# Will this change to a Trainium2 kernel pass its check?

The kernel runs 3 model parts in a row (falcon, hunyuan, whisper) on the 8 cores of one Trainium2 chip. It is written with Tile and Bass and kept as a source tree under src/, which a build step joins into one file. The check builds it, runs it in the instruction-level simulator with the race detector on, and compares the outputs with a reference. The source before the change passes.

## The change

~~~diff
--- a/src/common/layout.py
+++ b/src/common/layout.py
@@ -46,7 +46,7 @@
     se=(0, 1, 2, 0, 1, 5), s=(0, 1), st=(2, 4), row=(7,), pv=(6,),
     xot=(1, 2), mxt=(3,), acc=(0, 1, 2),
     cacc=(0, 1), cs=(3, 4, 7, 3, 0, 1, 4, 7), css=(2,), ctp=(5,), cpv=(6,), m2t=(2,), coacc=(0, 1, 7),
-    mean=(3,), var=(4,), gps=(5, 6, 5), bps=(7,), xps=(6, 7),
+    mean=(3,), var=(4,), gps=(6, 7, 6), bps=(5,), xps=(6, 7),
     up=(0, 1, 2, 3, 4, 5), dn=(0, 1, 2, 3, 4, 0, 1, 2, 3, 4, 0, 1, 2, 3, 4, 0, 1, 0),
 )
 WHISPER = dict(memT=R1, w_up=R0, w_down=R2, w_coO=R0 + 22528, w_coC=R0 + 25088)
--- a/src/hunyuan/ahead.py
+++ b/src/hunyuan/ahead.py
@@ -91,7 +91,7 @@
         k.stream.section("text", [plan_text(k)])
     last, ops = f.stored[2][1], {}
     for name, size, emit, free in (
-        ("small", 0.6, small, [f.down_pe[3, 2]]), ("text", 1.2, text, []), ("w_o", 4.0, w_o, []),
+        ("small", 0.6, small, [f.down_pe[3, 2]]), ("text", 2.6, text, []), ("w_o", 4.0, w_o, []),
         ("own_rows", 0.3, lambda: load_own_rows(k, k.nc.sync), [settled]),
         ("w_cq", 4.0, w_cq, [*turned, f.down_pe[3, 0]]),
     ):
--- a/src/hunyuan/plan.py
+++ b/src/hunyuan/plan.py
@@ -95,24 +95,22 @@
     turn_mix2(k, 0, 5)
     cross_values(k, 2, pt[2])
     pt.append(cross_turn(k, 3, p[3]))
+    part345 = k.keep("part345", [128, 33])
+    mod_matvec(k, wm345, k.cols, part345[:])
+    k.exchange.broadcast(k.m345[:], part345[:], repeat="R p t -> S p R t")
     accs = [k.bank("coacc", [128, 4, OWN], F32) for _ in range(3)]
     co_part(k, accs, 0, 5)
     cross_values(k, 3, pt[3])
     turn_mix2(k, 5, 8)
-    part345 = k.keep("part345", [128, 33])
-    mod_matvec(k, wm345, k.cols, part345[:])
-    k.exchange.broadcast(k.m345[:], part345[:], repeat="R p t -> S p R t")
     co_part(k, accs, 5, 8)
     turn_mix2(k, 8, KT)
     warm_pe(k, 1, 4)
+    mod_finish(k, k.m345[:, :, 0:2 * KT], k.modT[:, KT:3 * KT], k.vecT[:, KT:3 * KT])
+    prepare_up(k, 0, 3)
     co_part(k, accs, 8, KT)
-    mod_finish(k, k.m345[:, :, 2 * KT:3 * KT], k.modT[:, 3 * KT:4 * KT], k.vecT[:, 3 * KT:4 * KT])
-    split_gate(k)
 def ffn_up(k, load_next):
     nc = k.nc
     centre(k)
-    for g in (0, 4, 8):
-        gate_rows(k, g)
     for k0, k1 in ((0, 3), (3, KT)):
         k.exchange.broadcast(k.cAll[0][:, :, k0:k1, :], k.cT[:, 0, k0:k1, :], repeat="R p m t -> S p R m t")
     deviation(k)
@@ -122,8 +120,11 @@
     k.stream.after_arrival("w_down", k.wdn.loads(), k.rall[:])
     nc.scalar.preload_act_table(ACTF.Gelu_apprx_tanh)
     alloc_ffn(k)
-    mod_finish(k, k.m345[:, :, 0:2 * KT], k.modT[:, KT:3 * KT], k.vecT[:, KT:3 * KT])
-    prepare_up(k, 0, KT)
+    prepare_up(k, 3, KT)
+    mod_finish(k, k.m345[:, :, 2 * KT:3 * KT], k.modT[:, 3 * KT:4 * KT], k.vecT[:, 3 * KT:4 * KT])
+    split_gate(k)
+    for g in (0, 4, 8):
+        gate_rows(k, g)
     own_gate(k)
     load_next()
     up_first(k, {4: lambda: residual_rows(k)})
--- a/src/whisper/loads.py
+++ b/src/whisper/loads.py
@@ -27,6 +27,7 @@
     k.stream.section("whisper", [vectors(k), w_qkv, mem(0) + k.w_ck.loads(), mem(1, 2)])
 def load_rest(k):
     k.stream.section("whisper_rest", k.rest)
+    k.first += [tile[:] for tile in (k.w_oO, *k.mem[1:])]
 def vectors(k):
     rows = [
         ("rowsA", D, ("g_a", "b_a")), ("rowsB", D, ("g_c", "b_c", "g_m", "b_m")),
~~~

## Review

The diff gives gps banks 6, 7, 6 and bps bank 5 in src/common/layout.py, moves mod_finish, prepare_up, split_gate and gate_rows in plan.py, and appends to k.first. Which banks does every PSUM name in that table hold?

~~~text
$ cat -n src/common/layout.py | sed -n '1,75p'
1	KB = 1024
2	END = 207 * KB + 512
3	SHARED = (209920, END)
4	FALCON = dict(
5	    w_up0=0, w_up1=16 * KB,
6	    x_late=0,
7	    h_in=16 * KB,
8	    w_o=32 * KB,
9	    mix_in=48 * KB,
10	    outbuf=32 * KB,
11	    own=76 * KB,
12	    h2=64 * KB,
13	    x2=80 * KB,
14	    mix_src=88 * KB,
15	    x=92 * KB, xn=100 * KB, h=108 * KB, w_qkv=124 * KB, v=148 * KB, ka=153 * KB, qa=161 * KB, pt=169 * KB,
16	    mix=181 * KB, junk=182 * KB,
17	    w_up2=92 * KB, w_up3=108 * KB, w_down1=124 * KB, w_down2=140 * KB, recv=156 * KB, part=168 * KB,
18	    rest=181 * KB,
19	)
20	FALCON_KEPT = [(189 * KB, SHARED[0])]
21	FALCON_BANKS = dict(acc=(0, 1), s0=(2,), s1=(3,), st=(4,), pv=(6, 7))
22	R4 = 0
23	R0 = R4 + 24640
24	R5 = R0 + 32768
25	E1 = R5 + 13824
26	R2 = E1 + 21440
27	R1 = R2 + 34144
28	R3 = R1 + 30976
29	E2 = R3 + 16896
30	E3 = E2 + 23904
31	HUNYUAN = dict(
32	    wmod01=R2, bm01r=R2 + 11264, wqkv=R2 + 16896, bqkvr=R2 + 28512, cond=R2 + 29568, hrows=R2 + 29920,
33	    bqkv=R2 - 1056, sq=R2 - 1568, ss=R2 - 1184, hT=R2, zn=R2 + 30048, wmod2=R3, z=R3 + 5632,
34	    w_o=R1, w_cq=R0, w_co=R2, qT=R4, kT=R4 + 3072, V=R4 + 6144, pt=R4 + 8288, mix=R4 + 22112,
35	    memx=R0 + 8128, wckv=R5 + 8192,
36	    wmod345=R0, p=R4, cpt=R4 + 4096, mix2=R4 + 7168, mix2T=R4 + 9984, q2=R4 + 12096, x2b=R4 + 13632, csq=R4 + 15744,
37	    qc=R5, cT=R5 + 3072, x2rows=R5 + 5184, rall=R5 + 8000, x2tok=R5 + 11072, cAll=R3,
38	    w_up=R1, part=R1 + 16896, w_down=R0, gate=R0 + 16896, hid=R0 + 22528,
39	    t4=R4, o=R4 + 5632, xb=R4 + 7168, u3=R4 + 17856, recv=R2, outg=R2 + 16896,
40	)
41	EARLY = [(E1, R2 - 1568), (E2, E3)]
42	HUNYUAN_KEPT = [(E3, SHARED[0])]
43	HUNYUAN_BANKS = dict(
44	    condT=(5,), modps=(6, 7, 3), b01ps=(5,), bqkvps=(6,), turnh=(4,), turnv=(0,),
45	    tp=(4, 5, 6, 7),
46	    se=(0, 1, 2, 0, 1, 5), s=(0, 1), st=(2, 4), row=(7,), pv=(6,),
47	    xot=(1, 2), mxt=(3,), acc=(0, 1, 2),
48	    cacc=(0, 1), cs=(3, 4, 7, 3, 0, 1, 4, 7), css=(2,), ctp=(5,), cpv=(6,), m2t=(2,), coacc=(0, 1, 7),
49	    mean=(3,), var=(4,), gps=(5, 6, 5), bps=(7,), xps=(6, 7),
50	    up=(0, 1, 2, 3, 4, 5), dn=(0, 1, 2, 3, 4, 0, 1, 2, 3, 4, 0, 1, 2, 3, 4, 0, 1, 0),
51	)
52	WHISPER = dict(memT=R1, w_up=R0, w_down=R2, w_coO=R0 + 22528, w_coC=R0 + 25088)
53	WHISPER_EARLY = [(E1, R2), (E2, E3), (R4 + 9280, R4 + 17856)]
54	WHISPER_BESIDE = [(R3, E2), (R1 + 15360, R1 + 16896), (R5, R5 + 11072), (R4 + 17856, R0), (R0 + 31744, R5),
55	                  (R1 + 25344, R3), (R0 + 16896, R0 + 22528)]
56	WHISPER_BEHIND = [(R1 + 16896, R1 + 25344), (R0 + 26368, R0 + 31744), (R0 + 12800, R0 + 16896), (R4, R4 + 9280),
57	                  (R2 + 12800, R2 + 16896), (R2 + 19712, R1)]
58	WHISPER_KEPT = WHISPER_BESIDE + WHISPER_BEHIND
59	WHISPER_BANKS = dict(
60	    lnA=(5,), hT=(7, 5), b_qkv=(2,), xres=(3,), qk=(6,), v=(7,),
61	    qkT=(5,), qkcT=(7,), s=(6, 5, 7), sPT=(6,), smix=(5,),
62	    memT=(0, 1), kv=(2, 3, 4), kv_late=(6, 7),
63	    x=(5, 6), gram=(7,),
64	    cqrows=(0,), cqgb=(5,), cq=(7,), cqT=(7,), cqcT=(5,),
65	    cs=(0, 3), PT=(0, 3, 1, 4), norm=(0,), co=(2,), coc=(5,),
66	    upgb=(4,), x2t=(7,), up=(0, 1, 2, 3, 4), dn=(7, 5, 0), ln3=(6,), red=(4,),
67	)
68	def _apart(what, spans):
69	    spans = sorted(spans)
70	    for (_, end), (start, _) in zip(spans, spans[1:]):
71	        assert end <= start, (what, end, start)
72	def _of(places, **sizes):
73	    return [(places[key], places[key] + size) for key, size in sizes.items()]
74	def check():
75	    for kept in (FALCON_KEPT, HUNYUAN_KEPT + EARLY, WHISPER_KEPT + WHISPER_EARLY):
~~~

The table gives gps banks 5 and 6 and bps bank 7 before the change; afterwards gps shares 6 and 7 with xps, cpv and coacc, and bps shares 5 with up and ctp. In src/hunyuan/plan.py, named by the diff, in what order do the phases stand up to line 80?

~~~text
$ cat -n src/hunyuan/plan.py | sed -n '1,80p'
1	from src.common.base import ACTF, ALU, BF, F32, block
2	from src.common.evacuate import spread
3	from src.common.exchange import Block
4	from src.common.handover import Rows
5	from src.common.weights import Weight, rows_apart
6	from src.hunyuan.attention import self_attention
7	from src.hunyuan.config import D, E, H, HALF, HID, HT, KT, M_TXT, NT, OWN, SL
8	from src.hunyuan.context import warm_pe
9	from src.hunyuan.cross import (
10	    alloc_cross, co_part, cq_group, cq_norm, cross_scores, cross_turn, cross_values, text_share, turn_mix2,
11	)
12	from src.hunyuan.ffn import alloc_ffn, prepare_up, up_first, up_second
13	from src.hunyuan.mod import mod_finish, mod_matvec, plan_wmod
14	from src.hunyuan.norm2 import centre, deviation, gate_rows, own_gate, residual_rows, split_gate
15	from src.hunyuan.oproj import o_group, residual_base, square, turn_mix
16	from src.hunyuan.qkv import plan_wqkv
17	from src.hunyuan.vectors import plan_early_vectors, turn_vectors
18	def plan_first(k):
19	    k.wm01, plan_m01 = plan_wmod(k, "wmod01", 0, 22 * 128, pieces=2)
20	    vectors = plan_early_vectors(k)
21	    plan = [vectors[0:2], plan_m01[0:1], plan_m01[1:2], plan_m01[2:], vectors[2:], plan_wqkv(k)]
22	    return 3.0, lambda: k.stream.section("hunyuan", plan)
23	def take_rows(k, outbuf, stored):
24	    k.x = [outbuf[t // 2].view(D, 4 * (t % 2), 4) for t in range(NT)]
25	    k.x_stored = stored
26	def to_self_attention(k):
27	    nc = k.nc
28	    k.Kall = k.keep("Kall", [128, 8, 2, M_TXT], BF, "early")
29	    k.Vall = k.keep("Vall", [128, 8, 2, 2, E + 1], BF, "early")
30	    k.mixg = [k.keep(f"mixg{hf}", [HALF, 8, SL], BF, "early") for hf in range(2)]
31	    k.m2, k.m345 = (k.keep(f"mall{n}", [128, 8, n]) for n in (11, 33))
32	    k.exchange.open(Block([k.m2, k.Kall, k.Vall, *k.mixg], 5))
33	    k.cols = [block(j) for j in range(33)]
34	    part2 = k.keep("part2", [128, 11])
35	    def second():
36	        mod_matvec(k, k.wm2, k.cols[0:KT], part2[:])
37	        k.exchange.broadcast(k.m2[:], part2[:], repeat="R p t -> S p R t")
38	        text_share(k)
39	    self_attention(k, second, lambda: turn_vectors(k))
40	def load_w_co(k, store):
41	    k.stream.after_arrival("w_co", [], k.mixg[1][:])
42	    store()
43	    k.wco = square(k, "w_co", rows_apart)
44	    k.stream.section("w_co", [k.wco.loads()])
45	def to_x1(k):
46	    nc = k.nc
47	    nc.scalar.preload_act_table_set("natural_log_exp_and_others")
48	    k.xpT = k.keep("xpT", [128, KT, OWN])
49	    k.x1T = k.keep("x1T", [128, KT, OWN], F32, "early")
50	    k.x1b = k.keep("x1b", [128, KT, OWN], BF, "early")
51	    k.mixT = k.keep("mixT", [128, KT, OWN], BF, "early")
52	    k.u = k.ring("u", [128, 4, OWN], F32, 2, "early")
53	    mod_finish(k, k.m2[:], k.modT[:, 0:KT], k.vecT[:, 0:KT])
54	    residual_base(k)
55	    turn_mix(k, 0)
56	    warm_pe(k, 3, 7)
57	    turn_mix(k, 1)
58	    for g in range(0, KT, 4):
59	        o_group(k, g)
60	def to_x2(k):
61	    nc = k.nc
62	    k.rstd = k.keep("rstd", [128, OWN])
63	    k.qc = k.at("qc", [E, H, OWN], BF)
64	    k.cT = k.at("cT", [128, 2, KT, HALF], BF)
65	    k.x2rows = k.at("x2rows", [OWN, D], BF)
66	    k.rall = k.at("rall", [128, 8, OWN], F32)
67	    k.x2tok = k.at("x2tok", [128, NT, SL], BF)
68	    k.cAll = [k.at("cAll", [128, 8, KT, HALF], BF, plus=8448 * hf) for hf in range(2)]
69	    k.exchange.open(Block([k.m345, *k.cAll, k.rall, k.x2tok], 6))
70	    k.x2T = k.xpT
71	    alloc_cross(k)
72	    q2 = [cq_group(k, 0)]
73	    b0 = k.vcol["b_co"]
74	    nc.vector.tensor_tensor(k.x1T[:], k.x1T[:], spread(k.vecT[:, b0:b0 + KT], OWN), ALU.add)
75	    q2.append(cq_group(k, 1))
76	    cq_norm(k, 0, q2[0])
77	    q2.append(cq_group(k, 2))
78	    cq_norm(k, 1, q2[1])
79	    p, pt = [cross_scores(k, 0)], []
80	    q2.append(cq_group(k, 3))
~~~

The diff moves calls to split_gate, gate_rows, prepare_up, mod_finish and mod_matvec; those to centre, deviation and own_gate stay as unchanged lines beside them. In which files and lines of src/ are these defined, and where are the tiles gps, bps, xps, m345 and part345 used?

~~~text
$ grep -rnE 'def (split_gate|gate_rows|prepare_up|mod_finish|mod_matvec|centre|deviation|own_gate|co_part|turn_mix2|alloc_ffn|up_first|warm_pe|broadcast|bank|keep|after_arrival)\b|"(gps|bps|xps|coacc)"|m345|part345|\bk\.first\b' src
src/hunyuan/cross.py:118:def turn_mix2(k, m0, m1):
src/hunyuan/cross.py:125:def co_part(k, accs, k0, k1):
src/hunyuan/norm2.py:9:def centre(k):
src/hunyuan/norm2.py:18:def deviation(k):
src/hunyuan/norm2.py:24:def split_gate(k):
src/hunyuan/norm2.py:30:def gate_rows(k, g):
src/hunyuan/norm2.py:33:    ps = k.bank("gps", [128, 4, 128], F32)
src/hunyuan/norm2.py:38:def own_gate(k):
src/hunyuan/norm2.py:51:        tp = k.bank("xps", [128, 8, 128], BF)
src/hunyuan/plan.py:31:    k.m2, k.m345 = (k.keep(f"mall{n}", [128, 8, n]) for n in (11, 33))
src/hunyuan/plan.py:69:    k.exchange.open(Block([k.m345, *k.cAll, k.rall, k.x2tok], 6))
src/hunyuan/plan.py:84:    wm345, plan_m345 = plan_wmod(k, "wmod345", 33 * 128, 33 * 128)
src/hunyuan/plan.py:86:    k.stream.after_arrival("wm345", [*plan_m345, *k.wup.loads()], k.Vall[:])
src/hunyuan/plan.py:98:    accs = [k.bank("coacc", [128, 4, OWN], F32) for _ in range(3)]
src/hunyuan/plan.py:102:    part345 = k.keep("part345", [128, 33])
src/hunyuan/plan.py:103:    mod_matvec(k, wm345, k.cols, part345[:])
src/hunyuan/plan.py:104:    k.exchange.broadcast(k.m345[:], part345[:], repeat="R p t -> S p R t")
src/hunyuan/plan.py:109:    mod_finish(k, k.m345[:, :, 2 * KT:3 * KT], k.modT[:, 3 * KT:4 * KT], k.vecT[:, 3 * KT:4 * KT])
src/hunyuan/plan.py:125:    mod_finish(k, k.m345[:, :, 0:2 * KT], k.modT[:, KT:3 * KT], k.vecT[:, KT:3 * KT])
src/hunyuan/mod.py:51:def mod_matvec(k, pieces, cols, part):
src/hunyuan/mod.py:54:def mod_finish(k, every, dst, bias):
src/hunyuan/ffn.py:7:def alloc_ffn(k):
src/hunyuan/ffn.py:13:def prepare_up(k, k0, k1):
src/hunyuan/ffn.py:18:        k.bps = k.bank("bps", [128, HT, 2], F32)
src/hunyuan/ffn.py:36:def up_first(k, meanwhile):
src/hunyuan/context.py:13:def warm_pe(k, n, b):
src/whisper/mlp.py:107:    for ap in k.first:
src/whisper/plan.py:41:    k.first += [t[:] for t in shared if t is not k.OUT]
src/whisper/loads.py:26:    k.first += [load.tile[:] for load in [*w_qkv, *k.w_ck.loads(), *k.w_cq.loads(), *k.w_cv.loads()]]
src/common/arena.py:15:    def bank(self, name, shape, dtype, bank):
src/common/arena.py:52:    def keep(self, name, shape, dtype, frame=None):
src/common/arena.py:62:    def bank(self, key, shape, dtype, at=None, name=None):
src/common/stream.py:34:    def after_arrival(self, name, loads, ap):
src/common/exchange.py:52:    def broadcast(self, out, src, group=None, alone=False, **pattern):
src/common/context.py:30:    def keep(self, name, shape, dtype=F32, frame=None):
~~~

The order in to_x2 is printed up to line 80; gps is allocated at norm2.py line 33, bps at ffn.py line 18, coacc at plan.py line 98, m345 is an exchange target. What comes in the rest of plan.py, between wm345's load and up_second?

~~~text
$ cat -n src/hunyuan/plan.py | sed -n '80,145p'
80	    q2.append(cq_group(k, 3))
81	    cq_norm(k, 2, q2[2])
82	    p.append(cross_scores(k, 1))
83	    pt.append(cross_turn(k, 0, p[0]))
84	    wm345, plan_m345 = plan_wmod(k, "wmod345", 33 * 128, 33 * 128)
85	    k.wup = Weight(k, "w_up", rows_apart(k.ins["w_up"]), KT, HID, 3)
86	    k.stream.after_arrival("wm345", [*plan_m345, *k.wup.loads()], k.Vall[:])
87	    p.append(cross_scores(k, 2))
88	    cross_values(k, 0, pt[0])
89	    cq_norm(k, 3, q2[3])
90	    pt.append(cross_turn(k, 1, p[1]))
91	    p.append(cross_scores(k, 3))
92	    cross_values(k, 1, pt[1])
93	    pt.append(cross_turn(k, 2, p[2]))
94	    warm_pe(k, 2, 2)
95	    turn_mix2(k, 0, 5)
96	    cross_values(k, 2, pt[2])
97	    pt.append(cross_turn(k, 3, p[3]))
98	    accs = [k.bank("coacc", [128, 4, OWN], F32) for _ in range(3)]
99	    co_part(k, accs, 0, 5)
100	    cross_values(k, 3, pt[3])
101	    turn_mix2(k, 5, 8)
102	    part345 = k.keep("part345", [128, 33])
103	    mod_matvec(k, wm345, k.cols, part345[:])
104	    k.exchange.broadcast(k.m345[:], part345[:], repeat="R p t -> S p R t")
105	    co_part(k, accs, 5, 8)
106	    turn_mix2(k, 8, KT)
107	    warm_pe(k, 1, 4)
108	    co_part(k, accs, 8, KT)
109	    mod_finish(k, k.m345[:, :, 2 * KT:3 * KT], k.modT[:, 3 * KT:4 * KT], k.vecT[:, 3 * KT:4 * KT])
110	    split_gate(k)
111	def ffn_up(k, load_next):
112	    nc = k.nc
113	    centre(k)
114	    for g in (0, 4, 8):
115	        gate_rows(k, g)
116	    for k0, k1 in ((0, 3), (3, KT)):
117	        k.exchange.broadcast(k.cAll[0][:, :, k0:k1, :], k.cT[:, 0, k0:k1, :], repeat="R p m t -> S p R m t")
118	    deviation(k)
119	    k.exchange.broadcast(k.rall[:], k.rstd[:], repeat="R p t -> S p R t")
120	    k.exchange.broadcast(k.cAll[1][:], k.cT[:, 1, :, :], repeat="R p m t -> S p R m t")
121	    k.wdn = Weight(k, "w_down", rows_apart(k.ins["w_down"]), HT, D, 2)
122	    k.stream.after_arrival("w_down", k.wdn.loads(), k.rall[:])
123	    nc.scalar.preload_act_table(ACTF.Gelu_apprx_tanh)
124	    alloc_ffn(k)
125	    mod_finish(k, k.m345[:, :, 0:2 * KT], k.modT[:, KT:3 * KT], k.vecT[:, KT:3 * KT])
126	    prepare_up(k, 0, KT)
127	    own_gate(k)
128	    load_next()
129	    up_first(k, {4: lambda: residual_rows(k)})
130	    for ht in range(HT):
131	        up_second(k, ht)
132	def down_tiles(k):
133	    k.recv = [k.at("recv", [128, 8, SL], BF, plus=2816 * i) for i in range(NT)]
134	    k.outg = [Rows(k.at("outg", [128, 8, SL], BF, plus=2816 * i)) for i in range(NT)]
135	    return [*k.recv, *k.outg]
~~~

The grep pointed to ffn.py lines 7 to 36 for alloc_ffn, prepare_up, bps and up_first. Which memory and banks does prepare_up read and write, does it depend on alloc_ffn, and where is bps consumed?

~~~text
$ cat -n src/hunyuan/ffn.py | sed -n '1,75p'
1	from src.common.base import ALU, AXX, BF, ENG, F32, block
2	from src.common.evacuate import ACT, copy, gelu, hi_lo
3	from src.common.ordering import scoped
4	from src.common.tensor import accumulate
5	from src.common.topology import arms
6	from src.hunyuan.config import D, HALF, HT, KT, NT, SL
7	def alloc_ffn(k):
8	    k.hid = k.at("hid", [128, HT, NT, 128], BF)
9	    k.u3 = k.ring("u3", [128, 8, HALF], F32, 3)
10	    k.t4 = k.ring("t4", [128, 4, SL], F32, 2)
11	    k.o = k.ring("o", [128, SL], BF, NT)
12	@scoped
13	def prepare_up(k, k0, k1):
14	    nc = k.nc
15	    if k0 == 0:
16	        s3 = k.s3 = k.keep("s3", [128, KT, 2], BF)
17	        hi_lo(nc, s3[:, :, 0], s3[:, :, 1], k.modT[:, KT:2 * KT])
18	        k.bps = k.bank("bps", [128, HT, 2], F32)
19	        k.bup = k.keep("bup", [128, HT])
20	    for kt in range(k0, k1):
21	        w, s, last = k.wup.row(kt), k.s3[:, kt, :], kt == KT - 1
22	        accumulate(nc, [(k.bps[:, ht, :], w[:, block(ht)], s, ht == 0 and kt == 0, last) for ht in range(HT)])
23	        nc.vector.tensor_scalar(k.wup.row(kt), k.wup.row(kt), k.modT[:, 2 * KT + kt:2 * KT + kt + 1], None, ALU.mult)
24	    if k1 == KT:
25	        nc.vector.tensor_reduce(k.bup[:], k.bps[:], AXX, ALU.add)
26	        nc.vector.tensor_tensor(k.bup[:], k.bup[:], k.vecT[:, k.vcol["b_up"]:k.vcol["b_up"] + HT], ALU.add)
27	def up_matmul(k, up, hf, ht, kts=None):
28	    k.wup.stationary(k.nc, up[:], lambda kt: k.cAll[hf][:, :, kt, :], block(ht), kts)
29	def up_finish(k, up, hf, ht):
30	    nc = k.nc
31	    u = k.u3.next()
32	    nc.vector.tensor_tensor(u[:], up[:], k.rall[:, :, HALF * hf:HALF * hf + HALF], ALU.mult)
33	    dst = k.hid[:, ht, 3 * hf:3 * hf + 3, :].rearrange("p i (r j) -> p r i j", r=8)
34	    gelu(nc, dst, u[:].rearrange("p r (i j) -> p r i j", j=16), k.bup[:, ht:ht + 1])
35	@scoped
36	def up_first(k, meanwhile):
37	    ups = [k.bank("up", [128, 8, HALF], F32) for ht in range(HT)]
38	    for kt in range(KT):
39	        for ht in range(HT):
40	            up_matmul(k, ups[ht], 0, ht, [kt])
41	        if kt in meanwhile:
42	            meanwhile[kt]()
43	    for ht in range(HT):
44	        up_finish(k, ups[ht], 0, ht)
45	@scoped
46	def up_second(k, ht):
47	    up = k.bank("up", [128, 8, HALF], F32)
48	    up_matmul(k, up, 1, ht)
49	    up_finish(k, up, 1, ht)
50	class Down:
51	    def __init__(self, k):
52	        self.k, self.parts = k, {}
53	        self.units = {f"D{tt}{c}": (lambda tt=tt, c=c: self.chunk(tt, c)) for tt in range(NT) for c in range(3)}
54	    def chunk(self, tt, c):
55	        k, nc = self.k, self.k.nc
56	        if c == 0:
57	            at = ("part", 2816 * tt) if tt < 3 else ("recv", 2816 * (tt - 3))
58	            self.parts[tt] = k.at(at[0], [128, D], BF, "part", plus=at[1])
59	        part, cols = self.parts[tt], slice(512 * c, min(512 * c + 512, D))
60	        d = k.bank("dn", [128, 512], F32)[:, 0:cols.stop - cols.start]
61	        k.wdn.moving(nc, d, lambda ht: k.hid[:, ht, tt, :], cols)
62	        def out():
63	            copy(nc, ACT, part[:, cols], d)
64	            if cols.stop == D:
65	                how = dict(rearrange="R p (S n) -> S p R n", sizes={"n": SL})
66	                k.exchange.broadcast(k.recv[tt][:], part[:], "down", **how)
67	        return out
68	    def tile(self, tt):
69	        with self.k.nc.named_scope(f"down_tile{tt}"):
70	            for c in range(3):
71	                self.chunk(tt, c)()
72	    def finish(self, tt):
73	        k, nc = self.k, self.k.nc
74	        with nc.named_scope(f"down_finish{tt}"):
75	            r, o, t4 = k.recv[tt], k.o.next(), k.t4.next()
~~~

The grep pointed to norm2.py lines 9 to 51 for centre, deviation, split_gate, gate_rows, own_gate and xps. On which engines do these run and which of their tiles lie between the old and the new place of the gate work?

~~~text
$ cat -n src/hunyuan/norm2.py | sed -n '1,70p'
1	import concourse.bass as bass
2	from src.common.base import ALU, BF, F32
3	from src.common.evacuate import ACT, copy, hi_lo, spread
4	from src.common.norms import rsqrt_act
5	from src.common.ordering import scoped
6	from src.common.tensor import chain, turn
7	from src.hunyuan.config import D, HALF, KT, OWN, SL
8	@scoped
9	def centre(k):
10	    nc = k.nc
11	    mean = k.bank("mean", [128, OWN], F32)
12	    chain(nc, mean[:], [(k.ones[:, 0:128], k.x2b[:, m, :]) for m in range(KT)])
13	    for hf in range(2):
14	        ts = slice(HALF * hf, HALF * hf + HALF)
15	        total = mean[:, ts].unsqueeze(1).to_broadcast([128, KT, HALF])
16	        nc.vector.scalar_tensor_tensor(k.cT[:, hf, :, :], total, -1.0 / D, k.x2T[:, :, ts], ALU.mult, ALU.add)
17	@scoped
18	def deviation(k):
19	    nc = k.nc
20	    nc.vector.tensor_tensor(k.csq[:], k.cT[:], k.cT[:], ALU.mult)
21	    var = k.bank("var", [128, OWN], F32)
22	    chain(nc, var[:], [(k.ones[:, 0:128], k.csq[:, :, m, :]) for m in range(KT)])
23	    rsqrt_act(nc, k.rstd[:], var[:], 1.0 / D, k.eps)
24	def split_gate(k):
25	    nc = k.nc
26	    k.gate = k.at("gate", [128, D], F32)
27	    k.m5 = k.keep("m5", [128, KT, 2], BF)
28	    hi_lo(nc, k.m5[:, :, 0], k.m5[:, :, 1], k.modT[:, 3 * KT:4 * KT])
29	@scoped
30	def gate_rows(k, g):
31	    nc = k.nc
32	    n = min(4, KT - g)
33	    ps = k.bank("gps", [128, 4, 128], F32)
34	    for i in range(n):
35	        chain(nc, ps[:, i, :], [(k.m5[:, g + i, j:j + 1].to_broadcast([128, 128]), k.ident[:]) for j in range(2)])
36	    copy(nc, ACT, k.gate[:, 128 * g:128 * (g + n)], ps[:, 0:n, :].rearrange("p a b -> p (a b)"))
37	@scoped
38	def own_gate(k):
39	    pid = k.core.on(k.nc.scalar)
40	    k.gsl = k.keep("gsl", [128, SL])
41	    copy(k.nc, ACT, k.gsl[:], k.gate[:, bass.ds(pid * SL, SL)])
42	@scoped
43	def residual_rows(k):
44	    nc = k.nc
45	    gb = k.keep("gb5", [128, KT])
46	    b0 = k.vcol["b_down"]
47	    nc.vector.tensor_tensor(gb[:], k.modT[:, 3 * KT:4 * KT], k.vecT[:, b0:b0 + KT], ALU.mult)
48	    xb = k.at("xb", [128, KT, OWN], BF)
49	    nc.vector.tensor_tensor(xb[:], k.x2T[:], spread(gb[:], OWN), ALU.add)
50	    for m0, m1 in ((0, 6), (6, KT)):
51	        tp = k.bank("xps", [128, 8, 128], BF)
52	        turn(nc, [(tp[0:OWN, m - m0, :], xb[:, m, :]) for m in range(m0, m1)], k.ident)
53	        copy(nc, ACT, k.x2rows[:, 128 * m0:128 * m1], tp[0:OWN, 0:m1 - m0, :].rearrange("p a b -> p (a b)"))
54	    k.exchange.broadcast(k.x2tok[:], k.x2rows[:], rearrange="R (t j) (S n) -> S (R j) t n", sizes={"j": 16, "n": SL})
~~~

The grep pointed to cross.py lines 118 and 125 for turn_mix2 and co_part. How does co_part use the three coacc accumulators, when is each one closed, and which other banks do the cross helpers take?

~~~text
$ cat -n src/hunyuan/cross.py | sed -n '75,150p'
75	@scoped
76	def cq_norm(k, g, q2):
77	    nc = k.nc
78	    hs = slice(4 * g, 4 * g + 4)
79	    ss = k.bank("css", [OWN, 4], F32)
80	    for i in range(4):
81	        nc.tensor.matmul(ss[:, i:i + 1], q2[:, i, :], k.ones[0:E, 0:1], start=True, stop=True)
82	    rsqrt_act(nc, k.rq[:, hs], ss[:], 1.0 / E, k.eps)
83	@scoped
84	def cross_scores(k, g):
85	    nc = k.nc
86	    neg = k.cneg.next()
87	    sc = []
88	    for i in range(0, 4, 2):
89	        s = k.csps.next()
90	        for j in range(2):
91	            h = 4 * g + i + j
92	            nc.tensor.matmul(s[:, j, :], k.qc[0:E, h, :], k.Kall[0:E, h // 2, h % 2, :], start=True, stop=True)
93	        row_max(nc, neg[:, i:i + 2], s[:], negate=True)
94	        sc.append(s)
95	    nc.vector.tensor_tensor(neg[:], neg[:], k.rq[:, 4 * g:4 * g + 4], ALU.mult)
96	    p = k.p.next()
97	    for i in range(4):
98	        h = 4 * g + i
99	        exp_rows(nc, p[:, i, :], sc[i // 2][:, i % 2, :], neg[:, i:i + 1], k.rq[:, h:h + 1])
100	    return p
101	@scoped
102	def cross_turn(k, g, p):
103	    nc = k.nc
104	    tp = k.bank("ctp", [128, 8, OWN], BF)
105	    turn(nc, [(tp[:, 2 * i + j, :], p[:, i, block(j)]) for i in range(4) for j in range(2)], k.ident)
106	    pt = k.cpt.next()
107	    copy(nc, DVE, pt[:], tp[:])
108	    return pt
109	@scoped
110	def cross_values(k, g, pt):
111	    nc = k.nc
112	    pv = k.bank("cpv", [OWN, 4, E + 1], F32)
113	    for i in range(4):
114	        h = 4 * g + i
115	        chain(nc, pv[:, i, :], [(pt[:, 2 * i + j, :], k.Vall[:, h // 2, j, h % 2, :]) for j in range(2)])
116	    divide_by_sums(nc, k.mix2[:, 4 * g:4 * g + 4, :], pv, k.crec.next()[:])
117	@scoped
118	def turn_mix2(k, m0, m1):
119	    nc = k.nc
120	    m2 = k.mix2[:].rearrange("p h e -> p (h e)")
121	    tp = k.bank("m2t", [128, 8, OWN], BF)
122	    turn(nc, [(tp[:, m - m0, :], m2[:, block(m)]) for m in range(m0, m1)], k.ident)
123	    copy(nc, DVE, k.mix2T[:, m0:m1, :], tp[:, 0:m1 - m0, :])
124	@scoped
125	def co_part(k, accs, k0, k1):
126	    for g in range(0, KT, 4):
127	        n = min(4, KT - g)
128	        slots = []
129	        for mm in range(n):
130	            for kt in range(k0, k1):
131	                w, opens = k.wco.row(kt)[:, block(g + mm)], mm == 0 and kt == 0
132	                slots.append((accs[g // 4][:, mm, :], w, k.mix2T[:, kt, :], opens, kt == KT - 1))
133	        accumulate(k.nc, slots)
134	        if k1 == KT:
135	            co_finish(k, accs[g // 4], g, n)
136	def co_finish(k, acc, g, n):
137	    nc = k.nc
138	    nc.vector.tensor_tensor(k.x2T[:, g:g + n, :], acc[:, 0:n, :], k.x1T[:, g:g + n, :], ALU.add)
139	    copy(nc, ACT, k.x2b[:, g:g + n, :], k.x2T[:, g:g + n, :])
~~~

In ffn.py bps opens once, at kt 0 and ht 0, and is reduced when k1 is KT; norm2.py and cross.py lines 98 to 139 put nothing else in bank 5 between the halves. The hazards left include exchange counts for m345, tile release, and k.first. What do the exchange waits and broadcast counts do?

~~~text
$ cat -n src/common/exchange.py | sed -n '1,80p'
1	from concourse import bass
2	from contextlib import ExitStack
3	from typing import NamedTuple, Sequence
4	from src.common.base import CHIP, NC
5	from src.common.topology import address_of, arms, mask_of, reaching
6	class Block(NamedTuple):
7	    tiles: list
8	    slots: int
9	class Move(NamedTuple):
10	    lanes: Sequence
11	    pieces: list
12	    @staticmethod
13	    def of(lanes, src, to):
14	        return Move(lanes, [(src, to)])
15	def arrivals(plan, rank):
16	    moves = [move for sender in range(NC) for move in plan(sender)]
17	    return sum(len(m.lanes) for m in moves if any(to == rank for _, dsts in m.pieces for to, _ in dsts))
18	class Group:
19	    def __init__(self, slot):
20	        self.slot, self.due, self.sources = slot, dict.fromkeys(range(NC), 0), {r: [] for r in range(NC)}
21	    def sent(self, rank, count, aps):
22	        self.due[rank] += count
23	        self.sources[rank] += aps
24	class Exchange:
25	    def __init__(self, tc, stack):
26	        self.tc, self.nc = tc, tc.nc
27	        self.cc = self.block = None
28	        stack.push(self._leave)
29	    def _leave(self, failed, *_):
30	        if failed is None:
31	            self.close()
32	    def open(self, block):
33	        self.close()
34	        self.block = ExitStack()
35	        opened = self.tc.collective(replica_groups=CHIP, sems=block.slots, shared_outs=[t[:] for t in block.tiles])
36	        self.cc = self.block.enter_context(opened)
37	        self.slots, self.groups = list(self.cc.sems), {}
38	    def close(self):
39	        if self.block is not None:
40	            for name in self.groups:
41	                self.settle(name)
42	            self.block.close()
43	        self.block = None
44	    def slot(self):
45	        return self.slots.pop(0)
46	    def _group(self, name):
47	        if name is None:
48	            return None, {}
49	        if name not in self.groups:
50	            self.groups[name] = Group(self.slot())
51	        return self.groups[name], dict(local_sem=self.groups[name].slot)
52	    def broadcast(self, out, src, group=None, alone=False, **pattern):
53	        slot = self.slot()
54	        group, local = self._group(group)
55	        count = self.cc.remote_dma_broadcast_einops(out, src, remote_sem=slot, **pattern, **local)
56	        for rank in range(NC) if group else ():
57	            group.sent(rank, self.nc.gpsimd.remote_dma_broadcast_local_sem_inc, [src])
58	        self.cc.wait_inc(slot, count, acquire=[out], block_collective=alone)
59	    def send(self, slot, plan, group=None, then=None, engines=()):
60	        group, local = self._group(group)
61	        seen = set()
62	        for arm, rank in arms(self.tc, *engines):
63	            taken, moves, sources = 0, [], []
64	            for lanes, pieces in plan(rank):
65	                mask = mask_of(lanes)
66	                assert not mask & taken, (rank, lanes)
67	                taken |= mask
68	                aimed = []
69	                for src, dsts in pieces:
70	                    to = [(dst, address_of(arm, core, lanes)) for core, dst in dsts]
71	                    aimed.append(([src], [bass.Dst(dst, rid=pa.rid, pnc=pa.pnc, write_sem=slot.sem) for dst, pa in to]))
72	                    sources.append(src)
73	                if len(aimed) == 1:
74	                    moves.append(bass.RemoteDMATransfer(dma_engine_mask=mask, srcs=aimed[0][0], dsts=aimed[0][1]))
75	                else:
76	                    how = dict(pieces=aimed, alu_op=bass.HOSTGEN_ALU_COPY)
77	                    moves.append(bass.RemoteDMATransfer(dma_engine_mask=mask, **how))
78	            if moves:
79	                self.cc.remote_dma_fused(moves, **local)
80	            if rank not in seen and group:
~~~

The grep pointed to whisper/mlp.py line 107, where k.first is walked, and the diff appends w_oO and mem tiles to it in load_rest. What is done with each access pattern in k.first, on which engine and at what moment?

~~~text
$ cat -n src/whisper/mlp.py | sed -n '70,135p'
70	    spread_matmul(1)
71	    spread_copy(1)
72	    up(3)
73	    center(1)
74	    activate(0)
75	    up(4)
76	    activate(1)
77	    for m in (2, 3, 4):
78	        center(m)
79	        activate(m)
80	    down(k, dn)
81	def down(k, dn):
82	    nc = k.nc
83	    k.y3 = k.keep("y3", [128, NK, T], BF)
84	    parts = ((0, 5), (5, 8), (8, 10))
85	    def add(b, m):
86	        lo, hi = parts[b]
87	        row, hid = k.w_down.row(m), k.hid[:, m, :]
88	        slots = [(dn[b][:, j - lo, :], row[:, j::NK], hid, m == 0 and j == lo, m == NM - 1) for j in range(lo, hi)]
89	        return accumulate(nc, slots)
90	    for m in range(NM - 1):
91	        for b in range(3):
92	            add(b, m)
93	    outs = [(k.y3, k.y3[:, lo:hi, :], dn[b][:]) for b, (lo, hi) in enumerate(parts)]
94	    last = [(lambda b=b: add(b, NM - 1), dn[b], (DVE, ACT, DVE)[b], *outs[b]) for b in range(3)]
95	    k.drain.run("down", [k.hid, k.w_down.chunks[0][0]], last)
96	def exchange_partials(k):
97	    src = k.y3[:].rearrange("p j t -> p (j t)")
98	    k.exchange.broadcast(k.Y3[:], src, "local", rearrange="R (S s) f -> S (R s) f", sizes=dict(s=16))
99	def reduce_columns(k):
100	    nc = k.nc
101	    ps = k.bank("red", [T, CW], F32)
102	    for j in range(NK):
103	        nc.tensor.matmul(ps[:, j::NK], lhsT=k.Y3[:, T * j : T * j + T], rhs=k.every16[:], start=True, stop=True)
104	    k.yc = k.keep("yc", [T, CW], BF)
105	    nc.vector.tensor_tensor(out=k.yc[:], in0=ps[:], in1=k.res3[:], op=ALU.add)
106	def settle_exit(k):
107	    for ap in k.first:
108	        hold(k.nc.sync, ap)
109	def gather_output(k):
110	    nc = k.nc
111	    own = copy(nc, DVE, k.OUT[:, 0, :], k.yc[:])
112	    no_order(k.tc, own, k.mark["cleared"], "ordered through rstd")
113	    k.OUT.to_rank0(k.exchange, k.yc[:])
114	    settle_exit(k)
115	    for queue, first in ((nc.scalar, 4), (nc.sync, 0)):
116	        k.OUT.store(queue, k.out[:, CW * first : CW * (first + 4)], first, 4)
~~~

The diff's last hunk is in src/whisper/loads.py, in load_rest. Where are k.rest, w_oO, mem and k.first made, and are the added tiles allocated and loaded when load_rest runs?

~~~text
$ cat -n src/whisper/loads.py | sed -n '1,60p'
1	from src.common.base import BF, NC
2	from src.common.stream import Load
3	from src.common.vectors import rows_load, side_by_side
4	from src.common.weights import Weight, rows_along
5	from src.whisper.config import CW, D, NF, NK, NM, UP
6	def weight(k, name, cols, per=None, n=NK, **how):
7	    return Weight(k, name, rows_along(k.ins[name][:, :], n), n, cols, per, **how)
8	def load_first(k):
9	    ins, early = k.ins, "early"
10	    k.w_qkv = [weight(k, "w_" + n, CW, frame=early) for n in "qkv"]
11	    k.w_ck = weight(k, "w_ck", 320, 5, frame=early)
12	    k.mem = [k.ahead(f"mem{f}", [128, D], BF) for f in range(NF)]
13	    k.w_cv = weight(k, "w_cv", 320, 5, frame=early)
14	    k.w_oO = k.ahead("w_oO", [128, NC, CW], BF)
15	    k.w_oC = k.ahead("w_oC", [128, 2, CW], BF)
16	    k.w_cq = weight(k, "w_cq", CW, frame=early)
17	    memr = ins["mem"][:, :].rearrange("(f p) d -> p f d", p=128)
18	    wo = ins["w_o"][:, :].rearrange("(i r) c -> r i c", r=320)
19	    mid = ins["w_o"][:, :].rearrange("(i r) c -> i r c", r=320)[:, 128:192].rearrange("i (s q) c -> i s (q c)", q=2)
20	    def mem(*fs):
21	        return [Load(k.mem[f], [(k.mem[f][:], memr[:, f])]) for f in fs]
22	    w_o = [Load(k.w_oO, [(k.w_oO[:, 0::2], wo[0:128]), (k.w_oO[:, 1::2], wo[192:320])])]
23	    w_o += [Load(k.w_oC, [(k.w_oC[:].rearrange("p q c -> p (q c)"), mid)])]
24	    w_qkv = [w.load(0) for w in k.w_qkv]
25	    k.rest = [mem(3, 4), w_o + mem(5), k.w_cq.loads() + k.w_cv.loads()]
26	    k.first += [load.tile[:] for load in [*w_qkv, *k.w_ck.loads(), *k.w_cq.loads(), *k.w_cv.loads()]]
27	    k.stream.section("whisper", [vectors(k), w_qkv, mem(0) + k.w_ck.loads(), mem(1, 2)])
28	def load_rest(k):
29	    k.stream.section("whisper_rest", k.rest)
30	def vectors(k):
31	    rows = [
32	        ("rowsA", D, ("g_a", "b_a")), ("rowsB", D, ("g_c", "b_c", "g_m", "b_m")),
33	        ("rowsO", CW, ("b_o", "b_co", "b_down")), ("b_ck", 320, ("b_ck",)), ("b_cv", 320, ("b_cv",)),
34	        ("b_cq", CW, ("b_cq",)), ("b_up", UP, ("b_up",)),
35	    ]
36	    loads = []
37	    for name, width, inputs in rows:
38	        tile = k.ahead(name, [len(inputs), width], BF)
39	        setattr(k, name, tile)
40	        loads.append(rows_load(k, tile, inputs))
41	    k.b_qkv = k.ahead("b_qkv", [1, 3 * CW], BF)
42	    return loads + [side_by_side(k, k.b_qkv, ("b_q", "b_k", "b_v"), CW)]
43	def late_weights(k):
44	    k.w_coO = k.at("w_coO", [128, NC, CW], BF)
45	    k.w_coC = k.at("w_coC", [64, 4, CW], BF)
46	    wco = k.ins["w_co"][:, :].rearrange("(i r) c -> r i c", r=320)
47	    k.w_up = weight(k, "w_up", UP, 1, whole=True)
48	    k.w_down = weight(k, "w_down", D, 1, NM, whole=True)
49	    co = [Load(k.w_coO, [(k.w_coO[:, 0::2], wco[0:128])]), Load(k.w_coO, [(k.w_coO[:, 1::2], wco[192:320])])]
50	    co += [Load(k.w_coC, [(k.w_coC[:], wco[128:192])])]
51	    return co + k.w_up.loads() + k.w_down.loads(split=2)
~~~

The grep pointed to arena.py lines 15, 52 and 62 for bank and keep. How does keep place s3, bup and m5 when their order of allocation changes?

~~~text
$ cat -n src/common/arena.py | sed -n '1,80p'
1	from src.common.base import bytes_of
2	from src.common.layout import END
3	BANK = 2048
4	class Arena:
5	    def __init__(self, tc, stack):
6	        self.sbuf = stack.enter_context(tc.sbuf_pool(name="arena", bufs=1))
7	        self.psum = stack.enter_context(tc.psum_pool(name="banks", bufs=1))
8	        self.serial = 0
9	    def _name(self, name):
10	        self.serial += 1
11	        return f"{name}_{self.serial}"
12	    def tile(self, name, shape, dtype, offset):
13	        assert offset + bytes_of(shape, dtype) <= END, (name, shape, offset)
14	        return self.sbuf.tile(list(shape), dtype, name=self._name(name), offset=offset)
15	    def bank(self, name, shape, dtype, bank):
16	        return self.psum.tile(list(shape), dtype, name=self._name(name), offset=BANK * bank)
17	class Frame:
18	    def __init__(self, arena, spans):
19	        self.arena, self.spans = arena, [list(span) for span in spans]
20	    def take(self, size):
21	        for span in self.spans:
22	            if span[0] + size <= span[1]:
23	                span[0] += size
24	                return span[0] - size
25	        raise MemoryError(f"{size} bytes, left: {self.spans}")
26	    def tile(self, name, shape, dtype):
27	        return self.arena.tile(name, shape, dtype, self.take(bytes_of(shape, dtype)))
28	class Ring:
29	    def __init__(self, arena, name, shape, dtype, offset=0, n=1, banks=None):
30	        self.arena, self.name, self.shape, self.dtype = arena, name, shape, dtype
31	        self.offset, self.banks, self.turn = offset, banks, 0
32	        self.n = n if banks is None else len(banks)
33	    def next(self):
34	        k, self.turn = self.turn % self.n, self.turn + 1
35	        if self.banks is not None:
36	            return self.arena.bank(self.name, self.shape, self.dtype, self.banks[k])
37	        return self.arena.tile(self.name, self.shape, self.dtype, self.offset + k * bytes_of(self.shape, self.dtype))
38	class Turns:
39	    def __init__(self, tiles):
40	        self.tiles, self.turn = tiles, 0
41	    def next(self):
42	        self.turn += 1
43	        return self.tiles[(self.turn - 1) % len(self.tiles)]
44	class Memory:
45	    def __init__(self, arena, places, kept, banks, **frames):
46	        self.arena, self.places, self.banks = arena, places, banks
47	        self.kept = Frame(arena, kept)
48	        self.frames = {name: Frame(arena, spans) for name, spans in frames.items()}
49	        self.taken = dict.fromkeys(banks, 0)
50	    def at(self, key, shape, dtype, name=None, plus=0):
51	        return self.arena.tile(name or key, shape, dtype, self.places[key] + plus)
52	    def keep(self, name, shape, dtype, frame=None):
53	        return self.frame(frame).tile(name, shape, dtype)
54	    def frame(self, name):
55	        return self.kept if name is None else self.frames[name]
56	    def ring(self, key, shape, dtype, n=1, frame=None):
57	        if key in self.banks:
58	            return Ring(self.arena, key, shape, dtype, banks=self.banks[key])
59	        if key in self.places:
60	            return Ring(self.arena, key, shape, dtype, self.places[key], n)
61	        return Ring(self.arena, key, shape, dtype, self.frame(frame).take(n * bytes_of(shape, dtype)), n)
62	    def bank(self, key, shape, dtype, at=None, name=None):
63	        if at is None:
64	            banks = self.banks[key]
65	            at = banks[self.taken[key] % len(banks)]
66	            self.taken[key] += 1
67	        return self.arena.bank(name or key, shape, dtype, at)
~~~

bank in arena.py lines 62-67 takes tuples in turn, keep is first fit, and exchange.py lines 53-58 pop slots in program order, unchanged for the six broadcasts; mlp.py lines 106-108 hold k.first on sync, and w_oO and mem are ahead tiles from load_first. The diff raises text from 1.2 to 2.6 in ahead.py. Where does that size go, and which free lists stand beside it?

~~~text
$ cat -n src/hunyuan/ahead.py | sed -n '50,115p'
50	        steps, deps, tag = turn_steps(k, t0, t0 + 1), [mod, *applied[t0:t0 + 2]], f"turn{t0}"
51	        turned[t0 // 2] = []
52	        for n in range(0, len(steps), 2):
53	            (pe, us, emit), (engine, us_out, out) = steps[n:n + 2]
54	            first = op(f"{tag}.{n}", {pe: (us, emit)}, deps, 52.5 + 0.1 * t0, opens="tp", scope="h_" + tag)
55	            done = op(f"{tag}.{n}.out", {engine: (us_out, out)}, [first], 4, closes=[first], scope="h_" + tag)
56	            turned[t0 // 2].append(done)
57	    plan_qkv(k, f, op, turned, bias)
58	    settled = f.settle("settle_parts", "all", f.copied[3, 3], 9.0, 8.5)
59	    plan_text_kv(k, op, plan_loads(k, f, turned[NT // 2 - 1], settled), settled)
60	def plan_text_kv(k, op, loaded, settled):
61	    at = lambda name, engine, us, emit, deps, prio, **kw: op(
62	        f"h_text.{name}", {engine: (us, emit)}, deps, prio, scope="h_text", **kw)
63	    memory = at("alloc", "dve", 0.1, lambda: alloc_text(k), [settled], 4)
64	    turned, normed = [], []
65	    for g in range(2):
66	        tp = Later(lambda: k.bank("tp", [128, 4, 256], BF, name="ttp"))
67	        a = at(f"turn{g}", "pe", 0.55, lambda g=g, tp=tp: text_turn(k, g, tp.open()), [loaded, memory], 59, opens="tp")
68	        turned.append(at(f"turned{g}", "dve", 0.65, lambda g=g, tp=tp: text_turned(k, g, tp), [a], 5, closes=[a]))
69	    for i in range(2):
70	        kv, cell = Later(lambda: k.bank("tp", [128, 2, SL], F32, name="kv")), {}
71	        def scale(i=i, cell=cell):
72	            cell["ss"] = rms_scale(k, k.kz[i][:])
73	        a = at(f"kv{i}", "pe", 1.45, lambda i=i, kv=kv: text_kv(k, i, kv.open()), turned, 59, opens="tp")
74	        b = at(f"bias{i}", "dve", 0.6, lambda i=i, kv=kv: text_bias(k, i, kv), [a], 5, closes=[a])
75	        c = at(f"rms{i}", "act", 0.9, scale, [b], 5)
76	        normed.append(at(f"norm{i}", "dve", 0.3, lambda i=i, cell=cell: rms_apply(k, k.kz[i][:], cell["ss"], k.kn[i][:]), [c], 5))
77	    tq = Later(lambda: k.bank("tp", [128, 2, 2, 128], BF, name="tkn"))
78	    a = at("gain", "pe", 0.3, lambda: text_gain(k, tq.open()), normed, 59, opens="tp")
79	    at("gained", "act", 0.75, lambda: text_gained(k, tq), [a], 5, closes=[a])
80	def plan_loads(k, f, turned, settled):
81	    def w_o():
82	        k.wo = square(k, "w_o", lambda src: rows_along(src, KT))
83	        k.stream.section("w_o", [k.wo.loads()])
84	    def w_cq():
85	        k.wcq = square(k, "w_cq", rows_apart)
86	        k.stream.section("w_cq", [k.wcq.loads()])
87	    def small():
88	        k.wm2, plan_m2 = plan_wmod(k, "wmod2", 22 * 128, 11 * 128)
89	        k.stream.section("first", [plan_m2, plan_late_vectors(k)])
90	    def text():
91	        k.stream.section("text", [plan_text(k)])
92	    last, ops = f.stored[2][1], {}
93	    for name, size, emit, free in (
94	        ("small", 0.6, small, [f.down_pe[3, 2]]), ("text", 1.2, text, []), ("w_o", 4.0, w_o, []),
95	        ("own_rows", 0.3, lambda: load_own_rows(k, k.nc.sync), [settled]),
96	        ("w_cq", 4.0, w_cq, [*turned, f.down_pe[3, 0]]),
97	    ):
98	        last = ops[name] = f.load("h_" + name, size, emit, [last, *free], prio=61)
99	    return ops["text"]
100	def plan_qkv(k, f, op, turned, bias):
101	    def alloc():
102	        alloc_norm(k)
103	        alloc_heads(k)
104	        alloc_attention(k)
105	    ready = op("alloc", {"dve": (1.4, alloc)}, [f.down_pe[3, 3]], 4, scope="h_alloc")
106	    out = {}
107	    for tt in range(NT):
108	        tag, where = f"qkv{tt}", ("s0", "s1")[tt % 2]
109	        at = lambda what, engine, us, emit, deps, prio, tag=tag, **kw: op(
110	            f"h_{tag}.{what}", {engine: (us, emit)}, deps, prio, scope="h_" + tag, **kw)
111	        qk, vv = Later(lambda: f.acc("acc", (128, 2, SL), name="qk")), Later(lambda w=where: f.acc(w, (128, SL), name="vv"))
112	        tq, cell = Later(lambda: k.bank("tp", [128, 4, 128], BF, name="tq")), {}
113	        def matmul(tt=tt, qk=qk, vv=vv):
114	            qkv_matmul(k, tt, qk.open(), vv.open())
115	        def bias_out(tt=tt, qk=qk, vv=vv, cell=cell):
~~~

ahead.py lines 93-99 show that size is an argument of f.load beside an unchanged list of predecessors, and text stays after small. Those lines do not show how f.load uses it, nor hold's body, mod.py's bank or warm_pe's body, so those stay open. Does the changed kernel pass the check?

## Verdict

1. The change moves the m345 product earlier, splits prepare_up at kt 3 around the last co_part, moves the gate work later, gives gps banks 6, 7, 6 and bps bank 5, raises one load size and extends k.first.
2. Banks: bps now lives across co_part and centre to ffn.py line 25. coacc holds 0, 1 and 7 (layout.py line 48), so the old bank 7 would have collided; 5 does not. The last ctp in bank 5 is copied at cross.py line 107, before bps. mean and var take 3 and 4. gps takes 6 and 7 after coacc is read (cross.py line 138); xps and up in bank 5 come later.
3. Accumulation: bps opens at kt 0, ht 0 and closes at KT-1 (ffn.py lines 21-22), so the split keeps one group. s3, k.bps and bup are made at k0 0 and kept.
4. Data: mod_finish for modT KT to 3KT precedes prepare_up(0, 3); the gate part precedes split_gate, gate_rows, own_gate and residual_rows.
5. Exchange: exchange.py line 53 pops slots in program order, and m345 is still first of six.
6. SBUF: gate starts at R0+16896, hid at R0+22528; keep sizes are unchanged.
7. Open: the use of size in f.load, hold on the added ahead tiles, the modps turn and warm_pe. Predecessors at ahead.py line 98 are unchanged, so the load size is likely harmless.
8. The weightiest risk, bps beside coacc, is closed by the swap.

Forecast: passes.

## The check

~~~text
tile_stack_falcon_hunyuan_whisper.py: 51 modules, 3524 lines
Relative error of output 0 in the simulator: 4.741e-03
Relative error of output 1 in the simulator: 5.486e-03
Relative error of output 2 in the simulator: 7.072e-03
1 passed
~~~

## What the pass rests on

The check passed, with relative errors of 4.741e-03, 5.486e-03 and 7.072e-03 for outputs 0 to 2; it did not show which choice matters. The bank of bps beside live coacc is the likely one. Which lines of lib/concourse/tile.py name tile or the release of a pool tile?

~~~text
$ grep -rnE 'potentially conflicting|def tile\(|release|overlap' lib/concourse/tile.py
(library or docs, not printed)
~~~

The grep pointed to lib/concourse/tile.py line 1581 for tile and to lines 2724 to 2736 for pool releases; it did not show the release rule for an offset. How does tile, at lines 1581 onward, allot a tile?

~~~text
$ cat -n lib/concourse/tile.py | sed -n '1575,1654p'
(library or docs, not printed)
~~~

Those lines, in the context's own tile method, allot one pool per tile and did not show the rule for a fixed offset, which the Arena pool uses. In which files of the folder lib/concourse is an explicit offset of a pool tile named?

~~~text
$ grep -rnE 'waiting for tile slot|tile slot|explicit offset|fixed offset|offset: int \| None|releases? (the|its|earlier|every|any) (tile|slot|older)|potentially conflicting' lib/concourse
(library or docs, not printed)
~~~

The result names lib/concourse/tile_rust.pyi line 128 as a pool tile's offset parameter. Does its stub say how a tile at an offset treats an older tile whose accesses are not over?

~~~text
$ cat -n lib/concourse/tile_rust.pyi | sed -n '105,180p'
(library or docs, not printed)
~~~

The stub at tile_rust.pyi line 128 lists offset and line 174 a release, but does not show how a later tile treats an unfinished one. This patch returns bps alone to bank 7, the third coacc bank. Does the build stop on a wait for the slot, or does the run read overwritten sums?

The choice of bank 5 for bps keeps it apart from coacc, which holds banks 0, 1 and 7 while prepare_up(k, 0, 3) runs in to_x2. With bps in bank 7, its tile is placed over the third coacc tile, which co_part(k, accs, 8, KT) still adds to and co_finish still reads. The bps matmuls likely wait for coacc to be freed, while the last co_part stands behind them on the tensor engine, so Tile's scheduler should find a deadlock.

~~~diff
--- a/src/common/layout.py
+++ b/src/common/layout.py
@@ -46,7 +46,7 @@
     se=(0, 1, 2, 0, 1, 5), s=(0, 1), st=(2, 4), row=(7,), pv=(6,),
     xot=(1, 2), mxt=(3,), acc=(0, 1, 2),
     cacc=(0, 1), cs=(3, 4, 7, 3, 0, 1, 4, 7), css=(2,), ctp=(5,), cpv=(6,), m2t=(2,), coacc=(0, 1, 7),
-    mean=(3,), var=(4,), gps=(6, 7, 6), bps=(5,), xps=(6, 7),
+    mean=(3,), var=(4,), gps=(6, 7, 6), bps=(7,), xps=(6, 7),
     up=(0, 1, 2, 3, 4, 5), dn=(0, 1, 2, 3, 4, 0, 1, 2, 3, 4, 0, 1, 2, 3, 4, 0, 1, 0),
 )
 WHISPER = dict(memT=R1, w_up=R0, w_down=R2, w_coO=R0 + 22528, w_coC=R0 + 25088)
~~~

Deadlock at the build: Tile's scheduler likely reports that a core waits for a tile slot for bps, because the third coacc tile in bank 7 is released after matmuls that stand behind it.

~~~text
tile_stack_falcon_hunyuan_whisper.py: 51 modules, 3524 lines
E   concourse.bass_interp.DeadlockException: Deadlock detected!
E   Tile bps_626_12747 (needed by I-12749, InstMatmult from src/common/tensor.py:7) is waiting for a slot of tag 'offset=14336 bytes=2048 bufs=1 align_bytes=32' of pool 'banks' (bufs=1); all of that tag's slots are held by coacc_619_12623.
E   If the tiles on a line above must be live at the same time, raise bufs= for their tag or give some of them another tag.
E   If tiles on the same bytes must be live at the same time, give one of them other bytes, for example with offset= or a larger ring window.
Core 0 deadlocked waiting for tile slot bps_626_12747 (space=PSUM, bytes=262144, tag=Some("offset=14336 bytes=2048 bufs=1 align_bytes=32_banks_98")) in I-12749
(cores stuck: [0]; every core's waits and its program are in check.log)
1 failed
~~~

## Why

The change moves prepare_up(k, 0, 3) in src/hunyuan/plan.py ahead of co_part(k, accs, 8, KT), so bps is first written while the coacc tiles, in banks 0, 1 and 7, still await their last sums and the read in co_finish. In src/common/layout.py it moves bps from bank 7 to 5, and the check passed. With only bps put back in bank 7, Tile's scheduler stopped at the build: a bps matmul waited for the slot at offset 14336 (bank 7), held by coacc, whose last sums stand behind it. The runs do not isolate the m345 product, gps banks, text load size, gate work or k.first tiles. In this kernel, bps in bank 7 passed when first written after the last read of coacc; written earlier, it failed in bank 7 and passed in 5.

Read before the verdict: src/common/layout.py:1-75, src/hunyuan/plan.py:1-80, src/hunyuan/plan.py:80-145, src/hunyuan/ffn.py:1-75, src/hunyuan/norm2.py:1-70, src/hunyuan/cross.py:75-150, src/common/exchange.py:1-80, src/whisper/mlp.py:70-135, src/whisper/loads.py:1-60, src/common/arena.py:1-80, src/hunyuan/ahead.py:50-115.
